# Will this change to a Trainium2 kernel pass its check?

The kernel runs 3 model parts in a row (falcon, hunyuan, whisper) on the 8 cores of one Trainium2 chip. It is written with Tile and Bass and kept as a source tree under src/, which a build step joins into one file. The check builds it, runs it in the instruction-level simulator with the race detector on, and compares the outputs with a reference. The source before the change passes.

## The change

~~~diff
--- a/src/common/ffn.py
+++ b/src/common/ffn.py
@@ -55,4 +55,13 @@
         if us == SENT:
             return
         yield us
+def lagged(gens, lag):
+    waiting = []
+    for gen in gens:
+        yield from until_sent(gen)
+        waiting.append(gen)
+        if len(waiting) > lag:
+            yield from waiting.pop(0)
+    for gen in waiting:
+        yield from gen
 
--- a/src/common/stream.py
+++ b/src/common/stream.py
@@ -42,6 +42,8 @@
             self.tiles[load.name] = tile
     def load(self, tile, src):
         self.env.nc.sync.dma_start(out=tile, in_=src)
+    def small(self, tile, src):
+        self.env.nc.gpsimd.dma_start(out=tile, in_=src)
     def side(self, load, at):
         tile = self.env.tile(load.name, load.shape, BF, at)
         for dst, src in load.parts:
@@ -53,7 +55,7 @@
     def take(self, name):
         assert name in self.tiles, f"{name} has no room yet; ring holds {[e[0] for e in self.live]}"
         return self.tiles[name]
-    def done(self, *names):
+    def done(self, *names, last=None):
         self.live = [e for e in self.live if e[0] not in names]
-        self.pump()
+        self.pump(last)
 
--- a/src/common/vectors.py
+++ b/src/common/vectors.py
@@ -1,38 +1,44 @@
 from src.common.types import BF, F32
-def columns(env, name, entries, span, temp, bank):
-    nc = env.nc
-    counts = [v.shape[0] // w for _, v, w in entries]
-    total = sum(counts)
-    assert total <= 128
-    raw = env.tile(name + "_raw", [total, 128], BF, temp)
-    out = env.tile(name + "_col", [128, total], F32, span)
-    if any(w < 128 for _, _, w in entries):
-        nc.vector.memset(raw[:], 0.0)
-    at, views = 0, {}
-    for (key, v, w), n in zip(entries, counts):
-        env.stream.load(raw[at:at + n, 0:w], v[:].rearrange("(k p) -> k p", p=w))
-        views[key] = out[:, at:at + n]
-        at += n
-    turned = env.bank(name + "_ps", [128, total], BF, bank)
-    nc.tensor.transpose(turned[:], raw[:], env.consts.ident[0:total, 0:total])
-    nc.vector.tensor_copy(out[:], turned[:])
-    return views
+class Columns:
+    def __init__(self, env, name, entries, temp):
+        self.env, self.name, self.entries = env, name, entries
+        self.counts = [v.shape[0] // w for _, v, w in entries]
+        self.total = sum(self.counts)
+        assert self.total <= 128
+        self.raw = env.tile(name + "_raw", [self.total, 128], BF, temp)
+        if any(w < 128 for _, _, w in entries):
+            env.nc.gpsimd.memset(self.raw[:], 0.0)
+        at = 0
+        for (_, v, w), n in zip(entries, self.counts):
+            env.stream.small(self.raw[at:at + n, 0:w], v[:].rearrange("(k p) -> k p", p=w))
+            at += n
+    def turn(self, span, bank):
+        env, nc = self.env, self.env.nc
+        out = env.tile(self.name + "_col", [128, self.total], F32, span)
+        ps = env.bank(self.name + "_ps", [128, self.total], BF, bank)
+        nc.tensor.transpose(ps[:], self.raw[:], env.consts.ident[0:self.total, 0:self.total])
+        nc.vector.tensor_copy(out[:], ps[:])
+        at, views = 0, {}
+        for (key, _, _), n in zip(self.entries, self.counts):
+            views[key] = out[:, at:at + n]
+            at += n
+        return views
 def row(env, name, v, span):
     n = v.shape[0]
     t = env.tile(name, [1, n], BF, span)
-    env.stream.load(t[:], v[:].unsqueeze(0))
+    env.stream.small(t[:], v[:].unsqueeze(0))
     return t
 def rows_of(env, name, vs, span):
     t = env.tile(name, [1, sum(v.shape[0] for v in vs)], BF, span)
     at = 0
     for v in vs:
-        env.stream.load(t[:, at:at + v.shape[0]], v[:].unsqueeze(0))
+        env.stream.small(t[:, at:at + v.shape[0]], v[:].unsqueeze(0))
         at += v.shape[0]
     return t
 def spread(env, name, v, p, span):
     n = v.shape[0]
     t = env.tile(name, [p, n], BF, span)
-    env.stream.load(t[:], v[:].unsqueeze(0).broadcast_to([p, n]))
+    env.stream.small(t[:], v[:].unsqueeze(0).broadcast_to([p, n]))
     return t
 def add_row(env, ps, bias, rows, start=True, stop=False):
     env.nc.tensor.matmul(ps, env.consts.ones[0:1, 0:rows], bias, start=start, stop=stop)
--- a/src/falcon/alibi.py
+++ b/src/falcon/alibi.py
@@ -6,7 +6,7 @@
     g.memset(plan.k[E:E + 2, :, :], 1.0)
     g.memset(plan.q[E:K_AUG, :, :], 0.0)
     slope = env.tile("f_slope", [HEADS, 1], BF, temp)
-    env.stream.load(slope[:], env.ins["falcon_slope"][:].unsqueeze(1))
+    env.stream.small(slope[:], env.ins["falcon_slope"][:].unsqueeze(1))
     pos = env.tile("f_pos", [HEADS, T], F32, temp)
     g.iota(pos[:], pattern=[[1, T]], base=0, channel_multiplier=0, allow_small_or_imprecise_dtypes=True)
     slope_f = env.tile("f_slope_f", [HEADS, 1], F32, temp)
--- a/src/falcon/ffn.py
+++ b/src/falcon/ffn.py
@@ -1,11 +1,11 @@
 from src.common import ffn
-from src.common.ffn import until_sent
+from src.common.ffn import lagged, until_sent
 from src.common.owners import OWN2, REST
 from src.common.types import ALU
 from src.falcon.config import KD, MH, NEXT_M, PIECE
 FIRST = ((0, 3), (3, 3), (6, 3), (9, 2))
 LATER = ((NEXT_M, 3), (NEXT_M + 3, 2))
-SLOT, SENDS, RECVS = 3 * OWN2 * 8 * 2, 4, 3
+SLOT, SENDS, RECVS = 3 * OWN2 * 8 * 2, 4, 4
 def up(env, cols, h, hid, banks):
     for m in range(MH):
         ffn.up(env, lambda k: env.stream.take(f"f_wup{k // 4 * 4}")[:, k % 4, 128 * m:128 * m + 128], KD, h, slice(0, 8), m, hid,
@@ -23,18 +23,13 @@
             self.env.nc.vector.tensor_tensor(self.y[rows, c], ps, self.x1[rows, c], ALU.add)
         return self.sums.run(pieces, m0, count, rows, close, *how)
     def first(self, *how):
-        behind = None
-        for m0, count in FIRST:
-            gen = self.run(self.next, m0, count, slice(0, OWN2), *how)
-            yield from until_sent(gen)
-            if behind:
-                yield from behind
-            behind = gen
+        gens = [self.run(self.next, m0, count, slice(0, OWN2), *how) for m0, count in FIRST]
+        yield from lagged(gens[:-1], 1)
+        yield from until_sent(gens[-1])
         self.env.fill(7.0)
-        yield from behind
+        yield from gens[-1]
     def later(self, *how):
-        for m0, count in LATER:
-            yield from self.run(self.next, m0, count, slice(0, OWN2), *how)
-        for m0 in (0, 8):
-            yield from self.run(self.rest, m0, 8, slice(OWN2, OWN2 + REST), *how)
+        gens = [self.run(self.next, m0, count, slice(0, OWN2), *how) for m0, count in LATER]
+        gens += [self.run(self.rest, m0, 8, slice(OWN2, OWN2 + REST), *how) for m0 in (0, 8)]
+        return lagged(gens, len(gens))
 
--- a/src/falcon/stages.py
+++ b/src/falcon/stages.py
@@ -2,7 +2,7 @@
 from src.common.order import merge, run
 from src.common.owners import BLOCKS, rows_in_order
 from src.common.types import BF, F32
-from src.common.vectors import columns, row, spread
+from src.common.vectors import Columns, row, spread
 from src.falcon import ffn, mix, qkv
 from src.falcon.alibi import constant_rows
 from src.falcon.attend import Attend
@@ -20,9 +20,8 @@
         env, plan, ins = self.env, self.plan, self.env.ins
         span = plan.rest.again()
         n1 = Norm1(env, span)
-        cols = self.cols = columns(env, "f_vec", [
-            ("g_a", ins["falcon_g_a"], 128), ("b_a", ins["falcon_b_a"], 128), ("b_q", ins["falcon_b_q"], 128),
-            ("b_k", ins["falcon_b_k"], 128), ("b_up", ins["falcon_b_up"], 128)], plan.small, span, 7)
+        vec = [(n, ins[f"falcon_{n}"], 128) for n in ("g_a", "b_a", "b_q", "b_k", "b_up")]
+        cols = self.cols = Columns(env, "f_vec", vec, span).turn(plan.small, 7)
         bv = row(env, "f_bv", ins["falcon_b_v"], plan.small)
         xs = [n1.fetch(0)]
         env.stream.pump("f_wq1")
@@ -88,6 +87,7 @@
         self.norm = Norm2(env, self.own, self.x1, self.gain, self.bias, plan.small, plan.rest.start + 4096)
         mix.project(env, self.all_mix, self.b_o, self.norm, (0, 1, 2, 3))
         self.norm.finish()
+        env.fill(6.0)
     def send(self):
         env = self.env
         span = self.plan.rest.again()
@@ -97,10 +97,14 @@
         self.slots = span.again_from()
         self.alls = [env.tile("f_h2all", [128, 8, KD, PIECE], BF, span) for _ in range(4)]
         mine = Span(self.plan.att.start + 12 * 1024, 4096)
-        for q in range(4):
+        self.norm.send(0, self.alls[0], mine, 4)
+        env.stream.hold(self.alls[0][:])
+        env.stream.done(*[f"f_wo1{r}" for r in range(8)], last=f"f_wup{KD - 4}")
+        for q in range(1, 4):
             self.norm.send(q, self.alls[q], mine, 4 + q % 2)
         env.stream.hold(self.alls[3][:])
-        env.stream.done(*[f"f_wo1{r}" for r in range(8)])
+        env.stream.pump()
+        env.fill(8.0)
     def up(self):
         env = self.env
         for h, hid in zip(self.alls, (self.hid_x[:, :, 0:256], self.hid_x[:, :, 256:512], self.hid_y, self.hid_b)):
--- a/src/hunyuan/ffn.py
+++ b/src/hunyuan/ffn.py
@@ -24,19 +24,19 @@
                              bias[:, m:m + 1], banks[(m * groups + g) % len(banks)])
             if last and m % 3 == 2:
                 env.stream.done(f"h_wup{m - 2}")
-    def down(self, bias, chunks, span, banks, sum_banks, stream=None):
+    def down(self, bias, chunks, recvs, span, banks, sum_banks, stream=None):
         env, n = self.env, self.n
-        size, slots = max(c for _, c in chunks) * n * 8 * 2, self.bytes.again() if len(chunks) > 1 else span
-        at = [slots.take(size) for _ in range(4 if len(chunks) > 1 else 2)]
-        half = len(at) // 2
-        sums = ffn.Sums(env, lambda m, c: env.stream.take(f"h_wdn{m // 2 * 2}")[:, m % 2, c], MH, bias, at[:half], at[half:])
+        size, sends = max(c for _, c in chunks) * n * 8 * 2, self.bytes.again() if len(chunks) > 1 else span
+        send_at = [sends.take(size) for _ in chunks]
+        recv_at = [recvs.take(size) for _ in range(recvs.left // size)]
+        sums = ffn.Sums(env, lambda m, c: env.stream.take(f"h_wdn{m // 2 * 2}")[:, m % 2, c], MH, bias, send_at, recv_at)
         temp = env.tile(self.name + "_yt", [n, 512], F32, span)
         def close(ps, c):
             t = temp[:, 0:c.stop - c.start]
             env.nc.vector.tensor_tensor(t, ps, self.gate[0:n, c], ALU.mult)
             env.nc.vector.tensor_tensor(self.y[:, c], t, self.x[0:n, c], ALU.add)
-        for m0, count in chunks:
-            yield from sums.run(self.pieces, m0, count, slice(0, n), close, banks, sum_banks, stream)
+        gens = [sums.run(self.pieces, m0, count, slice(0, n), close, banks, sum_banks, stream) for m0, count in chunks]
+        return gens[0] if len(gens) == 1 else ffn.lagged(gens, len(recv_at))
 ALL_CHUNKS = ((0, D // 128),)
 assert NEXT + MORE == 96 and CHUNKS
 
--- a/src/hunyuan/self_attn.py
+++ b/src/hunyuan/self_attn.py
@@ -3,12 +3,12 @@
 from src.hunyuan.config import E, M_ROW, MINE, OWN, T, TILES
 HALF = T // 2
 class SelfAttention:
-    def __init__(self, env, q, k, v, span):
+    def __init__(self, env, q, k, v, span, exps):
         self.env, self.q, self.k, self.v = env, q, k, v
         self.low, self.inv = ([env.tile(n, [128, TILES], F32, span) for _ in range(MINE)] for n in ("h_low", "h_inv"))
         self.pad = [env.tile("h_pad", [128, TILES, M_ROW + 2], BF, span) for _ in range(MINE)]
         self.rows = env.tile("h_rows", [128, TILES, MINE, E], BF, span)
-        self.p_at = [span.take(TILES * T * 2) for _ in range(2)]
+        self.p_at = [exps.take(TILES * T * 2) for _ in range(2)]
         for t in self.pad:
             env.nc.gpsimd.memset(t[:], 0.0)
     def row_max(self, head, bank_pairs):
--- a/src/hunyuan/stages.py
+++ b/src/hunyuan/stages.py
@@ -5,7 +5,7 @@
 from src.common.owners import BLOCKS, MORE, NEXT, rows_in_order
 from src.common.turn import turn_all
 from src.common.types import ALU, BF, F32
-from src.common.vectors import add_row, columns, row, rows_of
+from src.common.vectors import Columns, add_row, row, rows_of
 from src.hunyuan import cross, cross_kv, modulate, plan, qkv
 from src.hunyuan.config import (BLOCKS3, CHUNKS, D, E, EPS, HEADS, KD, M_ROW, MEM, MH, MINE, N4, OWN, ROOT, SCALE, T,
                                 TILES, V_W)
@@ -21,16 +21,18 @@
         env.stream.side(w_ckv, temp)
         self.text = cross_kv.inputs(env, temp)
         self.cond = modulate.inputs(env, temp)
+        self.vec = (Columns(env, "h_gain", [(n, ins[f"hunyuan_g_{n}"], E) for n in ("qn", "kn", "cqn", "ckn")], self.small),
+                    Columns(env, "h_bup", [("b", ins["hunyuan_b_up"], 128)], self.small))
         env.stream.side(w_mod, self.keep.start)
     def before(self, temp, banks):
-        env, ins, keep = self.env, self.env.ins, self.keep
+        env, keep = self.env, self.keep
         span = temp.sub(6 * 1024)
         temp = temp.sub(temp.left)
-        g = columns(env, "h_gain", [(n, ins[f"hunyuan_g_{n}"], E) for n in ("qn", "kn", "cqn", "ckn")], self.small, span, banks[0])
+        g = self.vec[0].turn(self.small, banks[0])
         for n in g:
             env.nc.vector.tensor_scalar_mul(g[n], g[n], ROOT * (SCALE if "q" in n else 1.0))
         self.gain = {n: v[0:E, :] for n, v in g.items()}
-        self.b_up = columns(env, "h_bup", [("b", ins["hunyuan_b_up"], 128)], self.small, span, banks[0])["b"]
+        self.b_up = self.vec[1].turn(self.small, banks[0])["b"]
         yield 0.1
         every = yield from modulate.compute(env, *self.cond, span, banks)
         self.k_all = env.tile("h_k_all", [E, 8, MINE, MEM], BF, keep)
@@ -49,6 +51,8 @@
     def attention(self, work):
         env, nc = self.env, self.env.nc
         span = work.again()
+        self.late_rows = [row(env, f"h_b{n}", env.ins[f"hunyuan_b_{n}"], span) for n in ("cq", "co", "down")]
+        later = span.at
         q, k = (env.tile(n, [128, MINE, T], BF, span) for n in ("h_q", "h_k"))
         v = env.tile("h_v", [128, TILES, MINE, V_W], BF, span)
         nc.gpsimd.memset(q[64:128, :, :], 0.0)
@@ -59,9 +63,10 @@
         all_mix = [env.tile("h_all_mix", [E, 8, OWN], BF, span) for _ in range(MINE)]
         self.x1 = env.tile("h_x1", [OWN, D], F32, work.end - D * 4)
         self.xb = env.tile("h_xb", [OWN, D], BF, work.end - D * 6)
-        self.work = Span(work.start, work.end - D * 6 - work.start)
-        project = qkv.Project(env, self.h, self.rows[0], (self.gain["qn"], self.gain["kn"]), q, k, v, span)
-        att = SelfAttention(env, q, k, v, span)
+        self.work = Span(later, work.end - D * 6 - later)
+        both = span.sub(2 * TILES * T * 2)
+        project = qkv.Project(env, self.h, self.rows[0], (self.gain["qn"], self.gain["kn"]), q, k, v, both.again())
+        att = SelfAttention(env, q, k, v, span, both.again())
         ps = project.multiply(0, (0, 1, 2, 3), 4)
         for pair in range(qkv.PAIRS):
             n = project.norm(pair, ps)
@@ -107,10 +112,10 @@
             nc.gpsimd.tensor_tensor(self.x1[:, c], temp[:, c], x[:, c], ALU.add)
         env.stream.done(*[f"h_wo{r}" for r in range(8)])
     def cross_attention(self):
-        env, ins, nc = self.env, self.env.ins, self.env.nc
+        env, nc = self.env, self.env.nc
         span = self.work.again()
         span.take(D * 4)
-        b_cq, b_co = (row(env, f"h_b{n}", ins[f"hunyuan_b_{n}"], span) for n in ("cq", "co"))
+        b_cq, b_co, self.b_down = self.late_rows
         x_t, mix_t = (env.tile(n, [128, KD, OWN], BF, span) for n in ("h_xt", "h_mixt"))
         q_t = env.tile("h_cq", [128, HEADS, OWN], BF, span)
         mix = env.tile("h_cmix", [OWN, HEADS, E], BF, span)
@@ -139,7 +144,6 @@
         cross.output(env, mix_t, lambda k: env.stream.take(names[k])[:, 0, :], b_co, names, take, (0, 1, 2))
     def norm3(self, span, temp):
         env, nc = self.env, self.env.nc
-        self.b_down = row(env, "h_bdn", env.ins["hunyuan_b_down"], span)
         self.next_t = env.tile("h_next_t", [128, KD, NEXT], BF, span)
         self.more_t = env.tile("h_more_t", [128, KD, MORE], BF, span)
         self.x_more = env.tile("h_x_more", [MORE, D], F32, span)
@@ -158,25 +162,25 @@
                 env.evac.affine(dst[:, k, :], parts[k // 6][:, k % 6, t0:t0 + n], self.mod[4][:, c], self.mod[3][:, c])
         nc.gpsimd.dma_start(out=self.x_more[:], in_=self.x1[NEXT:OWN, :])
     def feed_next(self, y, span, more, banks, sum_banks):
-        self.y_next = y
+        self.y_next, recvs = y, span.again()
         part = Part(self.env, "h_next", NEXT, self.x1, self.gates[1], y)
         part.gather(self.next_t, span)
         self.send_more(more)
         self.env.fill(5.0)
         run(part.up(self.b_up, 1, span, banks))
-        down = part.down(self.b_down, ALL_CHUNKS, span, banks, sum_banks)
+        down = part.down(self.b_down, ALL_CHUNKS, span.sub(MH * 2 * NEXT * 8 * 2), span, banks, sum_banks)
         run(until_sent(down))
-        self.env.filler.add(self.feed_more(more, (6, 7), (6, 7)))
+        self.env.filler.add(self.feed_more(more, recvs, (6, 7), (6, 7)))
         self.env.fill(5.0)
         run(down)
     def send_more(self, span):
         self.y_more = self.env.tile("h_y_more", [MORE, D], BF, span)
         self.more = Part(self.env, "h_more", MORE, self.x_more, self.gates[1], self.y_more)
         self.more.gather(self.more_t, span, "late")
-    def feed_more(self, span, banks, sum_banks):
+    def feed_more(self, span, recvs, banks, sum_banks):
         env = self.env
         yield from self.more.up(self.b_up, 2, span, banks, last=True)
-        yield from self.more.down(self.b_down, CHUNKS, span, banks, sum_banks, "late")
+        yield from self.more.down(self.b_down, CHUNKS, recvs, span, banks, sum_banks, "late")
         env.stream.done(*[f"h_wdn{m}" for m in range(0, MH, 2)])
         self.every = env.nc.dram_tensor("hunyuan_every", [8, OWN, D], BF, addr_space="Shared")
         env.exchange.run([(self.every[:, 0:NEXT, :], self.y_next[:], {"repeat": "R p f -> S R p f"}),
--- a/src/schedule.py
+++ b/src/schedule.py
@@ -41,7 +41,7 @@
         falcon.send()
         falcon.up()
         env.filler.finish()
-        env.filler.add(falcon.down_later((6, 7), (4, 5)))
+        env.filler.add(falcon.down_later((6, 7), (6, 7)))
         falcon.down_first(hand_over.again())
         hunyuan.attention_input(falcon.y[0:OWN, 0:D], Span(work.end - 12 * 1024, 12 * 1024), free.again())
         env.filler.finish()
@@ -49,20 +49,19 @@
         early = Span(falcon.plan.att.end, work.end - 12 * 1024 - falcon.plan.att.end)
         mems = early.sub(7680)
         whisper = Whisper(env, Span(work.start, free.end - work.start - 2560))
-        whisper.fetch(*spots)
-        env.filler.add(whisper.before((mems.start, mems.start + 2560), (mems.start + 5120, free.end - 2560), Span(spots[0] + 6400, 1792), (6, 7)))
+        whisper.fetch(*spots, Span(spots[0] + 6400, 1792))
+        env.filler.add(whisper.before((mems.start, mems.start + 2560), (mems.start + 5120, free.end - 2560), (6, 7)))
         early = Span(mems.end, early.end - mems.end)
         hunyuan.attention(early)
         hunyuan.cross_attention()
-        hunyuan.norm3(hunyuan.work.again(), Span(hunyuan.work.start + 44 * 1024, 6 * 1024))
-        falcon.store()
-        parts = Span(hunyuan.work.start + 11 * 1024, 40 * 1024)
+        hunyuan.norm3(hunyuan.work.again(), Span(hunyuan.work.start + 40 * 1024, 6 * 1024))
+        parts = Span(hunyuan.work.start + 8 * 1024, 40 * 1024)
         hunyuan.feed_next(env.tile("h_y_next", [NEXT, D], BF, hand_over.start), parts.sub(10752), parts, (0, 1, 2), (3, 4, 5))
         x_at = hand_over.start + D * 2
         x = env.tile("w_x", [WT, WD], BF, x_at)
         env.exchange.gather(x[:], hunyuan.y_next[:, 0:WD], "R p f -> S (R p) f")
         env.fill(5.0)
-        whisper.run(x, x_at, Span(hunyuan.keep.start, 8192 + 5760), Span(parts.end, work.end - parts.end))
+        whisper.run(x, x_at, falcon.store, Span(hunyuan.keep.start, 8192 + 5760), Span(parts.end, work.end - parts.end))
         env.filler.finish()
         hunyuan.store()
 
--- a/src/whisper/ffn.py
+++ b/src/whisper/ffn.py
@@ -6,7 +6,8 @@
     nc = env.nc
     width = MH * 64
     w = env.stream.take("w_wup")
-    hid = env.tile("w_hid", [T, 2 * width], BF, span)
+    hid_at = span.take(4 * width)
+    hid = env.tile("w_hid", [T, 2 * width], BF, hid_at)
     for n in range(2):
         c = slice(width * n, width * n + width)
         ps = env.bank("w_up_ps", [T, width], F32, banks[n])
@@ -16,6 +17,7 @@
         nc.scalar.activation(hid[:, c], ps[:], ACTF.Gelu_apprx_tanh)
     env.stream.done("w_wup")
     env.fill(1.0)
+    later = span.at
     hid_t = env.tile("w_hid_t", [128, MH, T], BF, span)
     turn_all(env, hid_t, hid, T, 128, MH, banks[2:3])
     w = env.stream.take("w_wdn")
@@ -32,8 +34,8 @@
     add_row(env, ps[:], b_down[:], T)
     for r in range(8):
         nc.tensor.matmul(ps[:], env.consts.ident[0:T, 0:T], recv[:, r, :], start=False, stop=r == 7)
-    mine = env.tile("w_sum", [T, SLICE], F32, span)
-    every = env.tile("w_every", [T, 8, SLICE], F32, span)
+    mine = env.tile("w_sum", [T, SLICE], F32, hid_at)
+    every = env.tile("w_every", [T, 8, SLICE], F32, later)
     nc.vector.tensor_copy(mine[:], ps[:])
     env.exchange.gather(every[:], mine[:])
     nc.vector.tensor_tensor(y[:], every[:].rearrange("p s c -> p (s c)"), x[:], ALU.add)
--- a/src/whisper/stages.py
+++ b/src/whisper/stages.py
@@ -1,6 +1,6 @@
 from src.common.norms import norm_turn
 from src.common.types import BF, F32
-from src.common.vectors import columns, row, rows_of
+from src.common.vectors import Columns, row, rows_of
 from src.whisper import cross, cross_kv, ffn, plan, self_attn, wide
 from src.whisper.config import D, E, EPS, G, HEADS, K_AUG, KD, MEM, R_TILES, SCALE, T, V_W
 class Whisper:
@@ -8,22 +8,23 @@
         self.env, self.keep = env, keep
         self.k_t = env.tile("w_ck_t", [128, HEADS, MEM], BF, keep)
         self.v = env.tile("w_cv", [128, R_TILES, HEADS, V_W], BF, keep)
-    def fetch(self, k_at, v_at):
-        for load, at in zip(plan.loads_before(self.env.ins), (k_at, v_at)):
-            self.env.stream.side(load, at)
-    def before(self, mem_at, mem_t_at, temp, banks):
+    def fetch(self, k_at, v_at, temp):
         env, ins = self.env, self.env.ins
+        for load, at in zip(plan.loads_before(ins), (k_at, v_at)):
+            env.stream.side(load, at)
         vec = [(n, ins[f"whisper_{n}"], 128) for n in ("g_a", "b_a", "g_c", "b_c", "g_m", "b_m")]
-        self.cols = columns(env, "w_vec", vec, self.keep, temp, banks[0])
-        cb = env.ins["whisper_b_ck"]
+        cb = ins["whisper_b_ck"]
+        self.vec = [Columns(env, "w_vec", vec, temp), Columns(env, "w_bck2", [("b", cb[0:256], 128)], temp),
+                    Columns(env, "w_bck1", [("b", cb[256:G], 64)], temp)]
+        self.b_cv = row(env, "w_bcv", ins["whisper_b_cv"], temp)
+    def before(self, mem_at, mem_t_at, banks):
+        env = self.env
+        self.cols, two, one = (v.turn(self.keep, banks[0]) for v in self.vec)
         b_ck = env.tile("w_bck", [128, 3], F32, self.keep)
-        two = columns(env, "w_bck2", [("b", cb[0:256], 128)], self.keep, temp, banks[0])["b"]
-        one = columns(env, "w_bck1", [("b", cb[256:G], 64)], self.keep, temp, banks[0])["b"]
-        env.nc.vector.tensor_copy(b_ck[:, 0:2], two)
-        env.nc.vector.tensor_copy(b_ck[:, 2:3], one)
-        b_cv = row(env, "w_bcv", ins["whisper_b_cv"], temp)
-        yield from cross_kv.run(env, b_cv, b_ck[:], self.k_t, self.v, mem_at, mem_t_at, banks)
-    def run(self, x, y_at, keep, span):
+        env.nc.vector.tensor_copy(b_ck[:, 0:2], two["b"])
+        env.nc.vector.tensor_copy(b_ck[:, 2:3], one["b"])
+        yield from cross_kv.run(env, self.b_cv, b_ck[:], self.k_t, self.v, mem_at, mem_t_at, banks)
+    def run(self, x, y_at, quiet, keep, span):
         env, ins, nc, cols = self.env, self.env.ins, self.env.nc, self.cols
         x1 = env.tile("w_x1", [T, D], F32, keep)
         b_cq, b_up, b_down = (row(env, f"w_b{n}", ins[f"whisper_b_{n}"], keep) for n in ("cq", "up", "down"))
@@ -56,6 +57,7 @@
         env.fill(1.0)
         self_attn.to_rows(env, q_t, ps[0], SCALE, t, 4)
         env.fill(1.0)
+        quiet()
         cross.attend(env, q_t, self.k_t, self.v, mix, t, 1, 4, (0, 4), 5)
         t = temp.again()
         every = wide.gather_mix(env, mix, t, 4)
~~~

## Review

This read asks how Sums.run takes its send and receive slots, and what until_sent leaves pending when generators are interleaved by lagged.

~~~text
$ cat -n src/common/ffn.py | sed -n '1,57p'
1	from src.common.order import pe_us
2	from src.common.types import ACTF, BF, F32
3	from src.common.vectors import add_row
4	SENT = 0.0
5	def up(env, weight, kd, h, cores, m, hid, bias, bank):
6	    nc, t = env.nc, h.shape[3]
7	    n = cores.stop - cores.start
8	    ps = env.bank("up_ps", [128, n, t], F32, bank)
9	    for k in range(kd):
10	        nc.tensor.matmul(ps[:], weight(k), h[:, cores, k, :], start=k == 0, stop=k == kd - 1)
11	    nc.scalar.activation(hid[:, m, :], ps[:].rearrange("p r t -> p (r t)"), ACTF.Gelu_apprx_tanh, bias=bias)
12	    return pe_us(kd * n * t)
13	def down(env, weight, mh, hid, bank):
14	    ps = env.bank("dn_ps", [128, hid.shape[2]], F32, bank)
15	    for m in range(mh):
16	        env.nc.tensor.matmul(ps[:], weight(m), hid[:, m, :], start=m == 0, stop=m == mh - 1)
17	    return ps
18	def swap(env, recv, send, stream=None):
19	    flat = "p r j t -> p r (j t)"
20	    env.exchange.all_to_all(recv[:].rearrange(flat), send[:].rearrange(flat), stream=stream)
21	def total(env, recv, bias, rows, bank):
22	    nc, count, n = env.nc, recv.shape[2], rows.stop - rows.start
23	    ps = env.bank("sum_ps", [128, 128 * count], F32, bank)
24	    add_row(env, ps[rows, :], bias, n)
25	    for j in range(count):
26	        for r in range(8):
27	            nc.tensor.matmul(ps[rows, 128 * j:128 * j + 128], recv[:, r, j, :], env.consts.ident[:],
28	                             start=False, stop=j == count - 1 and r == 7)
29	    return ps[rows, :]
30	class Sums:
31	    def __init__(self, env, weight, mh, bias, send_at, recv_at):
32	        self.env, self.weight, self.mh, self.bias = env, weight, mh, bias
33	        self.send_at, self.recv_at, self.n = send_at, recv_at, 0
34	    def run(self, pieces, m0, count, rows, close, banks, sum_banks, stream=None):
35	        env, t, n = self.env, rows.stop - rows.start, 0
36	        send = env.tile("send", [128, 8, count, t], BF, self.send_at[self.n % len(self.send_at)])
37	        recv = env.tile("recv", [128, 8, count, t], BF, self.recv_at[self.n % len(self.recv_at)])
38	        self.n += 1
39	        for j in range(count):
40	            c = slice(128 * (m0 + j), 128 * (m0 + j) + 128)
41	            for hid, place, view in pieces:
42	                ps = down(env, lambda m: self.weight(m, c), self.mh, hid, banks[n % len(banks)])
43	                n += 1
44	                env.evac.copy(place(send, j), view(ps[:]))
45	                yield pe_us(self.mh * hid.shape[2])
46	        swap(env, recv, send, stream)
47	        yield SENT
48	        for j in range(0, count, 4):
49	            k = min(4, count - j)
50	            c = slice(128 * (m0 + j), 128 * (m0 + j + k))
51	            close(total(env, recv[:, :, j:j + k, :], self.bias[:, c], rows, sum_banks[(j // 4) % len(sum_banks)]), c)
52	            yield pe_us(8 * k * 128)
53	def until_sent(gen):
54	    for us in gen:
55	        if us == SENT:
56	            return
57	        yield us
~~~

src/common/ffn.py lines 36 to 52 showed both tiles of a chunk are made before its matmuls, the recv slot turning by modulo, and the close after SENT. This read asks how the filler interleaves generators with the main line and in what order fill and finish run.

~~~text
$ cat -n src/common/order.py | sed -n '1,30p'
1	from collections import deque
2	def run(gen):
3	    for _ in gen:
4	        pass
5	def merge(main, other, ahead=0):
6	    gens = [other] * ahead + [main]
7	    for g in gens:
8	        next(g, None)
9	    live = [main, other]
10	    while live:
11	        for g in list(live):
12	            if next(g, live) is live:
13	                live.remove(g)
14	class Fill:
15	    def __init__(self):
16	        self.queue = deque()
17	    def add(self, gen):
18	        self.queue.append(gen)
19	    def fill(self, us):
20	        while self.queue and us > 0:
21	            took = next(self.queue[0], None)
22	            if took is None:
23	                self.queue.popleft()
24	            else:
25	                us -= took
26	    def finish(self, count=None):
27	        for _ in range(len(self.queue) if count is None else count):
28	            run(self.queue.popleft())
29	def pe_us(columns, matmuls=0):
30	    return columns / 1950.0 + 0.003 * matmuls
~~~

This read asks which spans the stages receive in src/schedule.py.

~~~text
$ cat -n src/schedule.py | sed -n '1,67p'
1	from src.common.arena import Arena, Span
2	from src.common.consts import Consts
3	from src.common.env import Env
4	from src.common.evac import Evac
5	from src.common.exchange import Exchange
6	from src.common.order import Fill
7	from src.common.owners import NEXT
8	from src.common.stream import Stream
9	from src.common.types import BF, ENG
10	from src.falcon import plan as falcon_plan
11	from src.falcon.stages import Falcon
12	from src.hunyuan import plan as hunyuan_plan
13	from src.hunyuan.config import D, OWN
14	from src.hunyuan.stages import Hunyuan
15	from src.whisper import plan as whisper_plan
16	from src.whisper.config import D as WD, T as WT
17	from src.whisper.stages import Whisper
18	SBUF = 212736
19	CONST, HAND, KEEP, RING = 2560, 5632, 27 * 1024, 60 * 1024
20	def run(tc, ins, outs):
21	    pools = tc.sbuf_pool(name="sbuf", bufs=1), tc.psum_pool(name="psum", bufs=1)
22	    with pools[0] as sbuf, pools[1] as psum, tc.manual_schedule(engines={ENG.SP, ENG.PE}):
23	        env = Env(tc, ins, outs, Arena(sbuf, psum))
24	        span = Span(0, SBUF, "sbuf")
25	        env.consts = Consts(env, span.sub(CONST, "constants"))
26	        env.exchange, env.evac = Exchange(env), Evac(env)
27	        env.stream = Stream(env, span.sub(RING, "ring"))
28	        hand_over = span.sub(HAND, "hand-over")
29	        keep = span.sub(KEEP, "what does not depend on the layer before")
30	        work = span.sub(span.left, "work")
31	        env.stream.plan(falcon_plan.qkv_loads(ins) + falcon_plan.out_loads(ins))
32	        env.stream.plan(falcon_plan.ffn_loads(ins) + hunyuan_plan.loads(ins))
33	        env.stream.plan(whisper_plan.loads(ins))
34	        env.filler = Fill()
35	        falcon, hunyuan = Falcon(env, work.again()), Hunyuan(env, keep)
36	        falcon.projections()
37	        falcon.attention(hunyuan.fetch)
38	        free = Span(falcon.plan.att.start, 16896)
39	        env.filler.add(hunyuan.before(free.again(), (6, 7)))
40	        falcon.output()
41	        falcon.send()
42	        falcon.up()
43	        env.filler.finish()
44	        env.filler.add(falcon.down_later((6, 7), (4, 5)))
45	        falcon.down_first(hand_over.again())
46	        hunyuan.attention_input(falcon.y[0:OWN, 0:D], Span(work.end - 12 * 1024, 12 * 1024), free.again())
47	        env.filler.finish()
48	        spots = falcon.plan.att.end - 8 * 1024, work.end - 8 * 1024
49	        early = Span(falcon.plan.att.end, work.end - 12 * 1024 - falcon.plan.att.end)
50	        mems = early.sub(7680)
51	        whisper = Whisper(env, Span(work.start, free.end - work.start - 2560))
52	        whisper.fetch(*spots)
53	        env.filler.add(whisper.before((mems.start, mems.start + 2560), (mems.start + 5120, free.end - 2560), Span(spots[0] + 6400, 1792), (6, 7)))
54	        early = Span(mems.end, early.end - mems.end)
55	        hunyuan.attention(early)
56	        hunyuan.cross_attention()
57	        hunyuan.norm3(hunyuan.work.again(), Span(hunyuan.work.start + 44 * 1024, 6 * 1024))
58	        falcon.store()
59	        parts = Span(hunyuan.work.start + 11 * 1024, 40 * 1024)
60	        hunyuan.feed_next(env.tile("h_y_next", [NEXT, D], BF, hand_over.start), parts.sub(10752), parts, (0, 1, 2), (3, 4, 5))
61	        x_at = hand_over.start + D * 2
62	        x = env.tile("w_x", [WT, WD], BF, x_at)
63	        env.exchange.gather(x[:], hunyuan.y_next[:, 0:WD], "R p f -> S (R p) f")
64	        env.fill(5.0)
65	        whisper.run(x, x_at, Span(hunyuan.keep.start, 8192 + 5760), Span(parts.end, work.end - parts.end))
66	        env.filler.finish()
67	        hunyuan.store()
~~~

src/schedule.py line 22 shows SP and PE keep program order. This read asks what sizes plan.small, att and rest have.

~~~text
$ cat -n src/falcon/plan.py | sed -n '1,24p'
1	from src.common.stream import rows
2	from src.common.types import ALL, BF
3	from src.falcon.config import HEADS, KD, MH, T, TILES, V_W
4	SPEC = {
5	    "falcon_w_q": (None, ALL), "falcon_w_k": (None, ALL), "falcon_w_v": (None, ALL),
6	    "falcon_b_q": (ALL,), "falcon_b_k": (ALL,), "falcon_b_v": (ALL,), "falcon_slope": (ALL,),
7	    "falcon_w_up": (None, ALL), "falcon_b_up": (ALL,), "falcon_w_down": (ALL, None),
8	}
9	def qkv_loads(ins):
10	    return [rows(f"f_w{w}{part}", ins[f"falcon_w_{w}"], part * 1024, 8) for w in "qkv" for part in range(2)]
11	def out_loads(ins):
12	    return [rows(f"f_wo{p}{r}", ins["falcon_w_o"], 256 * r + 128 * p, 1) for p in range(2) for r in range(8)]
13	def ffn_loads(ins):
14	    up = [rows(f"f_wup{k}", ins["falcon_w_up"], 128 * k, 4) for k in range(0, KD, 4)]
15	    return up + [rows(f"f_wdn{m}", ins["falcon_w_down"], 128 * m, 2) for m in range(0, MH, 2)]
16	class Plan:
17	    def __init__(self, env, work):
18	        self.small = work.sub(10 * 1024, "falcon small")
19	        self.att = work.sub(25088, "falcon att")
20	        self.rest = work.sub(work.left, "falcon rest")
21	        att = self.att.again()
22	        self.q = env.tile("f_q", [128, HEADS, T], BF, att)
23	        self.k = env.tile("f_k", [128, HEADS, T], BF, att)
24	        self.v = env.tile("f_v", [128, TILES, HEADS, V_W], BF, att)
~~~

This grep asks for the constants of every config and of owners, which fix slot sizes and chunk counts.

~~~text
$ grep -rnE '^[A-Z][A-Z0-9_, ]* = |^CHUNKS|^ +\(|assert' src
src/hunyuan/stages.py:183:                          (self.every[:, NEXT:OWN, :], self.y_more[:], {"repeat": "R p f -> S R p f"})], "late")
src/hunyuan/cross.py:65:    assert HEADS * E == D
src/hunyuan/config.py:2:T, D, HID = 768, 1408, 6144
src/hunyuan/config.py:3:OWN, TILES = OWN2, 6
src/hunyuan/config.py:4:HEADS, E = 16, 88
src/hunyuan/config.py:5:MINE = 2
src/hunyuan/config.py:6:KD, MH = D // 128, HID // 8 // 128
src/hunyuan/config.py:7:MEM, MEM_D = 256, 1024
src/hunyuan/config.py:8:KM = MEM_D // 128
src/hunyuan/config.py:9:EPS = 1e-6
src/hunyuan/config.py:10:SCALE = 0.106600358
src/hunyuan/config.py:11:ROOT = float(E) ** 0.5
src/hunyuan/config.py:12:N4 = D // 4
src/hunyuan/config.py:13:BLOCKS3 = ((0, 512), (512, 512), (1024, 384))
src/hunyuan/config.py:14:CHUNKS = ((0, 3), (3, 3), (6, 3), (9, 2))
src/hunyuan/config.py:15:M_ROW = 96
src/hunyuan/config.py:16:V_W = E + 2
src/hunyuan/modulate.py:4:WIDTH = 6 * D // 8
src/hunyuan/modulate.py:5:PART = WIDTH // 3
src/hunyuan/plan.py:4:SPEC = {
src/hunyuan/plan.py:19:    assert KD * 128 == D
src/hunyuan/self_attn.py:4:HALF = T // 2
src/hunyuan/ffn.py:40:ALL_CHUNKS = ((0, D // 128),)
src/hunyuan/ffn.py:41:assert NEXT + MORE == 96 and CHUNKS
src/hunyuan/qkv.py:6:QK = 2 * MINE * E
src/hunyuan/qkv.py:7:PAIRS = 3
src/whisper/stages.py:69:        assert K_AUG == E + 2
src/whisper/cross.py:34:    assert MEM == 128 * R_TILES
src/whisper/config.py:1:T, D, HID = 96, 1280, 5120
src/whisper/config.py:2:HEADS, E = 5, 64
src/whisper/config.py:3:G = HEADS * E
src/whisper/config.py:4:KD, MH = D // 128, HID // 8 // 128
src/whisper/config.py:5:MEM = 1536
src/whisper/config.py:6:R_TILES = MEM // 128
src/whisper/config.py:7:HALF = MEM // 2
src/whisper/config.py:8:EPS = 1e-5
src/whisper/config.py:9:SCALE = 0.125
src/whisper/config.py:10:N4 = D // 4
src/whisper/config.py:11:CHUNKS = ((0, 128), (128, 128), (256, 64))
src/whisper/config.py:12:K_AUG = 66
(94 lines in all)
~~~

This read asks where cross_attention, norm3 and feed_next place their tiles in the second half of src/hunyuan/stages.py, from the output projection to the feed-forward stages.

~~~text
$ cat -n src/hunyuan/stages.py | sed -n '91,170p'
91	        ps = [env.bank("h_y_ps", [OWN, width], F32, b) for b, (_, width) in enumerate(BLOCKS3)]
92	        def add(r, i, n, stop):
93	            at, width = BLOCKS3[n]
94	            nc.tensor.matmul(ps[n][:], all_mix[i][:, r, :], env.stream.take(f"h_wo{r}")[:, i, at:at + width], start=False, stop=stop)
95	        for n, (at, width) in enumerate(BLOCKS3):
96	            add_row(env, ps[n][:], self.rows[1][:, at:at + width], OWN)
97	        for r in range(8):
98	            for n in range(3):
99	                add(r, 0, n, False)
100	        env.fill(2.0)
101	        for n, (at, width) in enumerate(BLOCKS3):
102	            for r in range(8):
103	                add(r, 1, n, r == 7)
104	            c = slice(at, at + width)
105	            nc.vector.tensor_tensor(temp[:, c], ps[n][:], gate[:, c], ALU.mult)
106	            nc.vector.tensor_tensor(self.xb[:, c], temp[:, c], x[:, c], ALU.add)
107	            nc.gpsimd.tensor_tensor(self.x1[:, c], temp[:, c], x[:, c], ALU.add)
108	        env.stream.done(*[f"h_wo{r}" for r in range(8)])
109	    def cross_attention(self):
110	        env, ins, nc = self.env, self.env.ins, self.env.nc
111	        span = self.work.again()
112	        span.take(D * 4)
113	        b_cq, b_co = (row(env, f"h_b{n}", ins[f"hunyuan_b_{n}"], span) for n in ("cq", "co"))
114	        x_t, mix_t = (env.tile(n, [128, KD, OWN], BF, span) for n in ("h_xt", "h_mixt"))
115	        q_t = env.tile("h_cq", [128, HEADS, OWN], BF, span)
116	        mix = env.tile("h_cmix", [OWN, HEADS, E], BF, span)
117	        self.stats = env.tile("h_n3_st", [OWN, 3, 6], F32, span)
118	        temp = span.sub(15 * 1024)
119	        for k0, count in ((0, 4), (4, 4), (8, 3)):
120	            turn_all(env, x_t[:, k0:k0 + count, :], self.xb[:, 128 * k0:], OWN, 128, count, (4, 5))
121	        cross.queries(env, x_t, b_cq, self.gain["cqn"], q_t, temp.again(), (0, 1, 2, 3), (4, 5))
122	        att = cross.Attend(env, q_t, self.k_all, self.v_all, mix, temp.again())
123	        flat, done = mix[:].rearrange("p h e -> p (h e)"), 0
124	        att.scores(0, 0)
125	        for g in range(HEADS // 4):
126	            if g + 1 < HEADS // 4:
127	                att.scores(g + 1, 2 * ((g + 1) % 2))
128	            env.fill(1.5)
129	            att.sums(g, 4, 5)
130	            upto = (g + 1) * N4 // 128
131	            turn_all(env, mix_t[:, done:upto, :], flat[:, 128 * done:], OWN, 128, upto - done, (4,))
132	            done = upto
133	        def take(n, ps):
134	            at, width = BLOCKS3[n]
135	            c = slice(at, at + width)
136	            nc.vector.tensor_tensor(self.x1[:, c], ps, self.x1[:, c], ALU.add)
137	            nc.vector.bn_stats(self.stats[:, n, :], self.x1[:, c])
138	        names = [f"h_wco{k}" for k in range(KD)]
139	        cross.output(env, mix_t, lambda k: env.stream.take(names[k])[:, 0, :], b_co, names, take, (0, 1, 2))
140	    def norm3(self, span, temp):
141	        env, nc = self.env, self.env.nc
142	        self.b_down = row(env, "h_bdn", env.ins["hunyuan_b_down"], span)
143	        self.next_t = env.tile("h_next_t", [128, KD, NEXT], BF, span)
144	        self.more_t = env.tile("h_more_t", [128, KD, MORE], BF, span)
145	        self.x_more = env.tile("h_x_more", [MORE, D], F32, span)
146	        mv, inv = env.tile("h_n3_mv", [OWN, 2], F32, temp), env.tile("h_n3_inv", [OWN, 1], F32, temp)
147	        xn = env.tile("h_n3_xn", [OWN, D], BF, temp)
148	        nc.vector.bn_aggr(mv[:], self.stats[:])
149	        inv_sqrt(env, inv[:], mv[:, 1:2], EPS, temp, "h_n3")
150	        normalize(env, xn[:], self.x1[:], mv[:, 0:1], inv[:])
151	        env.fill(5.0)
152	        parts = [env.bank("h_n3_ps", [128, 6, OWN], BF, b) for b in (4, 5)]
153	        for k in range(KD):
154	            nc.tensor.transpose(parts[k // 6][:, k % 6, :], xn[:, 128 * k:128 * k + 128], env.consts.ident[0:OWN, 0:OWN])
155	        for dst, t0, n in ((self.next_t, 0, NEXT), (self.more_t, NEXT, MORE)):
156	            for k in range(KD):
157	                c = slice(k, k + 1)
158	                env.evac.affine(dst[:, k, :], parts[k // 6][:, k % 6, t0:t0 + n], self.mod[4][:, c], self.mod[3][:, c])
159	        nc.gpsimd.dma_start(out=self.x_more[:], in_=self.x1[NEXT:OWN, :])
160	    def feed_next(self, y, span, more, banks, sum_banks):
161	        self.y_next = y
162	        part = Part(self.env, "h_next", NEXT, self.x1, self.gates[1], y)
163	        part.gather(self.next_t, span)
164	        self.send_more(more)
165	        self.env.fill(5.0)
166	        run(part.up(self.b_up, 1, span, banks))
167	        down = part.down(self.b_down, ALL_CHUNKS, span, banks, sum_banks)
168	        run(until_sent(down))
169	        self.env.filler.add(self.feed_more(more, (6, 7), (6, 7)))
170	        self.env.fill(5.0)
~~~

This grep asks for each fill, finish and filler call in src, and for the constants of owners and Falcon.

~~~text
$ grep -rnE '\.fill\(|filler|^(MH|KD|PIECE|OWN2|REST|NEXT|MORE|NEXT_M|BLOCKS|T, D|HEADS|KD, MH|D)\b.*=|^ENG|stream\.(hold|pump)' src
src/hunyuan/stages.py:48:        env.stream.hold(self.h[:])
src/hunyuan/stages.py:72:                env.fill(3.0)
src/hunyuan/stages.py:79:        env.fill(2.0)
src/hunyuan/stages.py:85:        env.fill(1.0)
src/hunyuan/stages.py:100:        env.fill(2.0)
src/hunyuan/stages.py:128:            env.fill(1.5)
src/hunyuan/stages.py:151:        env.fill(5.0)
src/hunyuan/stages.py:165:        self.env.fill(5.0)
src/hunyuan/stages.py:169:        self.env.filler.add(self.feed_more(more, (6, 7), (6, 7)))
src/hunyuan/stages.py:170:        self.env.fill(5.0)
src/hunyuan/cross.py:29:        env.fill(2.5)
src/hunyuan/config.py:2:T, D, HID = 768, 1408, 6144
src/hunyuan/config.py:4:HEADS, E = 16, 88
src/hunyuan/config.py:6:KD, MH = D // 128, HID // 8 // 128
src/whisper/stages.py:45:        env.fill(2.0)
src/whisper/stages.py:49:        env.fill(5.0)
src/whisper/stages.py:56:        env.fill(1.0)
src/whisper/stages.py:58:        env.fill(1.0)
src/whisper/stages.py:62:        env.fill(5.0)
src/whisper/cross.py:14:        env.fill(1.0)
src/whisper/cross.py:21:    env.fill(1.0)
src/whisper/config.py:1:T, D, HID = 96, 1280, 5120
src/whisper/config.py:2:HEADS, E = 5, 64
src/whisper/config.py:4:KD, MH = D // 128, HID // 8 // 128
src/whisper/ffn.py:18:    env.fill(1.0)
src/whisper/ffn.py:30:    env.fill(5.0)
src/schedule.py:34:        env.filler = Fill()
src/schedule.py:39:        env.filler.add(hunyuan.before(free.again(), (6, 7)))
src/schedule.py:43:        env.filler.finish()
src/schedule.py:44:        env.filler.add(falcon.down_later((6, 7), (4, 5)))
src/schedule.py:47:        env.filler.finish()
src/schedule.py:53:        env.filler.add(whisper.before((mems.start, mems.start + 2560), (mems.start + 5120, free.end - 2560), Span(spots[0] + 6400, 1792), (6, 7)))
src/schedule.py:64:        env.fill(5.0)
src/schedule.py:66:        env.filler.finish()
src/common/owners.py:1:NEXT, MORE, REST = 12, 84, 32
src/common/owners.py:2:OWN2 = NEXT + MORE
src/common/owners.py:3:BLOCKS = ((0, NEXT, 0), (NEXT, MORE, 8 * NEXT), (OWN2, REST, 8 * OWN2))
src/common/env.py:5:        self.consts = self.stream = self.exchange = self.evac = self.filler = None
src/common/env.py:7:        self.filler.fill(us)
src/common/types.py:7:ENG = mybir.EngineType
(54 lines in all)
~~~

This grep asks which pages describe when a tile with a fixed offset takes over overlapping bytes, and what ends the older tile.

~~~text
$ grep -rnE 'overlap|offset=|first write|releas|superseded|another tensor' docs
(library or docs, not printed)
~~~

This read asks which bytes and banks the Hunyuan feed-forward part uses, where the change keeps one send slot per chunk.

~~~text
$ cat -n src/hunyuan/ffn.py | sed -n '1,41p'
1	from src.common import ffn
2	from src.common.owners import MORE, NEXT
3	from src.common.types import ALU, BF, F32
4	from src.hunyuan.config import CHUNKS, D, KD, MH
5	class Part:
6	    def __init__(self, env, name, n, x, gate, y):
7	        self.env, self.name, self.n, self.x, self.gate, self.y = env, name, n, x, gate, y
8	    def gather(self, mine, span, stream=None):
9	        env = self.env
10	        self.bytes = span.sub(9 * KD * self.n * 2)
11	        self.h = env.tile(self.name + "_hall", [128, 8, KD, self.n], BF, self.bytes.start)
12	        env.exchange.gather(self.h[:].rearrange("p r k t -> p r (k t)"), mine[:].rearrange("p k t -> p (k t)"), stream=stream)
13	    def up(self, bias, groups, span, banks, last=False):
14	        env, n = self.env, 8 // groups
15	        self.hid = env.tile(self.name + "_hid", [128, MH, 8 * self.n], BF, span)
16	        cores = [slice(n * g, n * g + n) for g in range(groups)]
17	        hids = [self.hid[:, :, c.start * self.n:c.stop * self.n] for c in cores]
18	        self.pieces = [(hid, lambda send, j, c=c: send[:, c, j, :], lambda ps: ps.rearrange("p (r t) -> p r t", t=self.n))
19	                       for c, hid in zip(cores, hids)]
20	        for m in range(MH):
21	            w = env.stream.take(f"h_wup{m // 3 * 3}")
22	            for g in range(groups):
23	                yield ffn.up(env, lambda k: w[:, k, 128 * (m % 3):128 * (m % 3) + 128], KD, self.h, cores[g], m, hids[g],
24	                             bias[:, m:m + 1], banks[(m * groups + g) % len(banks)])
25	            if last and m % 3 == 2:
26	                env.stream.done(f"h_wup{m - 2}")
27	    def down(self, bias, chunks, span, banks, sum_banks, stream=None):
28	        env, n = self.env, self.n
29	        size, slots = max(c for _, c in chunks) * n * 8 * 2, self.bytes.again() if len(chunks) > 1 else span
30	        at = [slots.take(size) for _ in range(4 if len(chunks) > 1 else 2)]
31	        half = len(at) // 2
32	        sums = ffn.Sums(env, lambda m, c: env.stream.take(f"h_wdn{m // 2 * 2}")[:, m % 2, c], MH, bias, at[:half], at[half:])
33	        temp = env.tile(self.name + "_yt", [n, 512], F32, span)
34	        def close(ps, c):
35	            t = temp[:, 0:c.stop - c.start]
36	            env.nc.vector.tensor_tensor(t, ps, self.gate[0:n, c], ALU.mult)
37	            env.nc.vector.tensor_tensor(self.y[:, c], t, self.x[0:n, c], ALU.add)
38	        for m0, count in chunks:
39	            yield from sums.run(self.pieces, m0, count, slice(0, n), close, banks, sum_banks, stream)
40	ALL_CHUNKS = ((0, D // 128),)
41	assert NEXT + MORE == 96 and CHUNKS
~~~

The docs grep pointed to docs/trainium-docs/programming-models/02-tile.md lines 48 to 61. Two hazards stand out: Part.down gives lag 2 over 2 recv slots, so chunk 2 is sent into slot 0 before chunk 0 closes; and h_more_hid may meet h_x1. What does Tile do when the older tile is read later?

~~~text
$ cat -n docs/trainium-docs/programming-models/02-tile.md | sed -n '44,80p'
(library or docs, not printed)
~~~

Lines 48 to 62 of 02-tile.md showed that a first write waits for the last use of older tiles, so recv reuse delays a swap. The h_more_hid bytes 187136 to 195200 meet h_x1 at 194816. Does the filler already reach feed_more there, given the yields of whisper cross_kv?

~~~text
$ cat -n src/whisper/cross_kv.py | sed -n '1,46p'
1	from src.common.turn import turn_all
2	from src.common.types import BF, F32
3	from src.common.vectors import add_row
4	from src.whisper.config import CHUNKS, D, E, G, HALF, HEADS, KD, R_TILES
5	def run(env, b_cv, b_ck, k_t, v, mem_at, mem_t_at, banks):
6	    nc, ins, tiles = env.nc, env.ins, R_TILES // 2
7	    nc.gpsimd.memset(k_t[E:E + 2, :, :], 1.0)
8	    nc.gpsimd.memset(v[:], 1.0)
9	    w_ck, w_cv = env.stream.take("w_wck"), env.stream.take("w_wcv")
10	    mems, turned = {}, {}
11	    def fetch(j):
12	        if j < tiles:
13	            mems[j] = env.tile("w_mem", [128, D], BF, mem_at[j % 2])
14	            env.stream.load(mems[j][:], ins["whisper_mem"][128 * j:128 * j + 128, :])
15	    def turn(j):
16	        if j < tiles:
17	            turned[j] = env.tile("w_mem_t", [128, KD, 128], BF, mem_t_at[j % 2])
18	            turn_all(env, turned[j], mems[j], 128, 128, KD, banks[0:1])
19	            fetch(j + 2)
20	    fetch(0)
21	    fetch(1)
22	    yield 0.3
23	    turn(0)
24	    yield 0.7
25	    for j in range(tiles):
26	        turn(j + 1)
27	        yield 0.7
28	        mem_t, cols = turned[j], slice(128 * j, 128 * j + 128)
29	        ps = env.bank("w_cv_ps", [128, G], F32, banks[1])
30	        add_row(env, ps[:], b_cv[:], 128)
31	        for k in range(KD):
32	            nc.tensor.matmul(ps[:], mem_t[:, k, :], w_cv[:, k, :], start=False, stop=k == KD - 1)
33	        env.evac.copy(v[:, j, :, 0:E], ps[:].rearrange("p (h e) -> p h e", h=HEADS))
34	        yield 1.7
35	        for c, (at, width) in enumerate(CHUNKS):
36	            ps = env.bank("w_ck_ps", [128, 128], F32, banks[c % 2])
37	            for k in range(KD):
38	                nc.tensor.matmul(ps[0:width, :], w_ck[:, k, at:at + width], mem_t[:, k, :], start=k == 0, stop=k == KD - 1)
39	            for i in range(width // E):
40	                p = slice(E * i, E * i + E)
41	                env.evac.affine(k_t[0:E, at // E + i, cols], ps[p, :], 1.0, b_ck[p, c:c + 1])
42	            yield 0.7
43	    half = R_TILES // 2
44	    moves = [(k_t[0:E, i, HALF:], k_t[0:E, i, 0:HALF]) for i in range(HEADS)]
45	    moves.append((v[:, half:, :, :].rearrange("p j h e -> p (j h e)"), v[:, 0:half, :, :].rearrange("p j h e -> p (j h e)")))
46	    env.exchange.swap_pair(moves, "pair")
~~~

This read asks how many fills cross.queries makes before feed_next, as the filler queue is consumed in order.

~~~text
$ cat -n src/hunyuan/cross.py | sed -n '1,65p'
1	from src.common.norms import head_norm
2	from src.common.order import run
3	from src.common.softmax import weigh
4	from src.common.turn import turn_all
5	from src.common.types import ACTF, ALU, AX, BF, F32
6	from src.common.vectors import add_row
7	from src.hunyuan.config import BLOCKS3, D, E, EPS, HEADS, KD, MEM, N4, OWN, V_W
8	class Dense:
9	    def __init__(self, env, weight, bias, blocks, banks):
10	        self.env, self.weight, self.blocks = env, weight, blocks
11	        self.ps = [env.bank("h_y_ps", [OWN, width], F32, b) for b, (_, width) in zip(banks, blocks)]
12	        for ps, (at, width) in zip(self.ps, blocks):
13	            add_row(env, ps[:], bias[:, at:at + width], OWN)
14	    def add(self, n, k, lhs, stop):
15	        at, width = self.blocks[n]
16	        self.env.nc.tensor.matmul(self.ps[n][:], lhs, self.weight(k)[:, at:at + width], start=False, stop=stop)
17	def queries(env, x_t, bias, gain, q_t, span, banks, turn_banks):
18	    names = [f"h_wcq{k}" for k in range(KD)]
19	    dense = Dense(env, lambda k: env.stream.take(names[k])[:, 0, :], bias, [(N4 * n, N4) for n in range(4)], banks)
20	    qn = env.tile("h_cqn", [OWN, HEADS, E], BF, span)
21	    for half in range(2):
22	        for k in range(KD):
23	            for n in (2 * half, 2 * half + 1):
24	                dense.add(n, k, x_t[:, k, :], k == KD - 1)
25	            if half:
26	                env.stream.done(names[k])
27	        head_norm(env, qn[:, 8 * half:8 * half + 8, :], [dense.ps[n][:] for n in (2 * half, 2 * half + 1)], 4, E, EPS, span.sub(3328), "h_cq")
28	    for half in range(2):
29	        env.fill(2.5)
30	        h = slice(8 * half, 8 * half + 8)
31	        turn_all(env, q_t[:, h, :], qn[:, h, :].rearrange("p h e -> p (h e)"), OWN, E, 8, turn_banks[half:half + 1], scale=gain)
32	class Attend:
33	    def __init__(self, env, q_t, k_all, v_all, mix, span):
34	        self.env, self.q_t, self.k_all, self.v_all, self.mix = env, q_t, k_all, v_all, mix
35	        self.low, self.inv = (env.tile(n, [OWN, HEADS], F32, span) for n in ("h_clow", "h_cinv"))
36	        self.p = env.tile("h_cp", [OWN, HEADS, MEM], BF, span)
37	        self.p_t = env.tile("h_cpt", [128, HEADS, 2, OWN], BF, span)
38	    def scores(self, g, bank):
39	        env, nc = self.env, self.env.nc
40	        ps = env.bank("h_cs_ps", [OWN, 4, MEM], F32, bank)
41	        for i in range(4):
42	            h = 4 * g + i
43	            nc.tensor.matmul(ps[:, i, :], self.q_t[0:E, h, :], self.k_all[:, h // 2, h % 2, :], start=True, stop=True)
44	        nc.vector.tensor_reduce(self.low[:, 4 * g:4 * g + 4], ps[:], AX.X, ALU.max, negate=True)
45	        for i in range(4):
46	            h = 4 * g + i
47	            nc.scalar.activation(self.p[:, h, :], ps[:, i, :], ACTF.Exp, bias=self.low[:, h:h + 1])
48	    def sums(self, g, turn_bank, out_bank):
49	        env, h = self.env, slice(4 * g, 4 * g + 4)
50	        turn_all(env, self.p_t[:, h, :, :].rearrange("p h j t -> p (h j) t"), self.p[:, h, :].rearrange("p h r -> p (h r)"), OWN, 128, 8, [turn_bank])
51	        run(weigh(env, lambda h: [((j, h), self.p_t[:, h, j, :]) for j in range(2)],
52	                  lambda jh: self.v_all[:, jh[1] // 2, jh[0], jh[1] % 2, 0:E + 1], h, E, self.mix[:, h, :], self.inv[:, h], out_bank))
53	def output(env, mix_t, weight, bias, names, take, banks):
54	    dense = Dense(env, weight, bias, BLOCKS3, banks)
55	    early = KD - 3
56	    for k in range(early):
57	        for n in range(3):
58	            dense.add(n, k, mix_t[:, k, :], False)
59	        env.stream.done(names[k])
60	    for n in range(3):
61	        for k in range(early, KD):
62	            dense.add(n, k, mix_t[:, k, :], k == KD - 1)
63	        take(n, dense.ps[n][:])
64	    env.stream.done(*names[early:])
65	    assert HEADS * E == D
~~~

src/whisper/cross_kv.py showed yields of 0.3, 0.7 and six times 4.5, which is 28.0. The fills before line 170 of src/hunyuan/stages.py sum to 3+2+1+2+2.5+2.5+6+5+5 = 29.0, and a fill's overrun is not deducted from the next one, so feed_more likely takes the fill at line 170. The remaining question is whether the h_more_hid and h_x1 overlap closes a cycle.

## Verdict

1. The change moves parts to hunyuan.work.start + 8192 and starts hunyuan.work 3*2816 = 8448 bytes later. work.start = 132608 + 7680 + 8448 = 148736, so parts starts at 156928.
2. h_more_hid: 156928 + 10752 + 2816 (h_y_more) + 16640 (gather bytes) = 187136, size 6*672*2 = 8064, end 195200. h_x1 starts at early.end - 5632 = 200448 - 5632 = 194816. They share 384 bytes. Before, parts began at 151552, so hid ended at 189824 and nothing met.
3. Tile makes the first write of h_more_hid wait for the last use of h_x1, the close of the h_next part. That close needs total's matmuls on PE.
4. fill(5.0) at src/hunyuan/stages.py:170 stands before run(down). At 11*4*84/1950 = 1.895 per yield it emits three up groups on banks 6, 7, 6. The third needs bank 6, which the first activation frees by writing h_more_hid. PE keeps program order, so total stands behind it: a cycle.
5. Sums with lag 2 over 10752 // 4032 = 2 recv slots: swap 2 waits for close 0, whose PE work does not need swap 2; closed. Falcon has 4 slots for 4 later chunks; closed.
6. The early hunyuan.before, the Whisper constants, the later store and w_sum stay open, weighed lower.

Forecast: deadlock.

## The check

~~~text
tile_stack_falcon_hunyuan_whisper.py: 45 modules, 1801 lines
E   concourse.bass_interp.DeadlockException: Deadlock detected!
E   Tile w_bqkv_6465 (needed by I-6466, InstDMACopy from src/common/stream.py:46) is waiting for a slot of tag 'offset=197888 bytes=1920 bufs=1 align_bytes=32' of pool 'sbuf' (bufs=1); live tiles on the bytes of that tag's free slots: h_x1_3848.
E   Tile w_bo_6469 (needed by I-6470, InstDMACopy from src/common/stream.py:46) is waiting for a slot of tag 'offset=199808 bytes=2560 bufs=1 align_bytes=32' of pool 'sbuf' (bufs=1); live tiles on the bytes of that tag's free slots: h_x1_3848.
E   Tile w_wo02_6502 (needed by I-6503, InstDMACopy from src/common/stream.py:44) is waiting for a slot of tag 'offset=32512 bytes=2560 bufs=1 align_bytes=32' of pool 'sbuf' (bufs=1); live tiles on the bytes of that tag's free slots: h_wup0_4739.
E   Tile recv_6732 (needed by I-6886, InstRemoteDMABroadcastHostgenTriggerAnt from src/common/exchange.py:9) is waiting for a slot of tag 'offset=156928 bytes=4032 bufs=1 align_bytes=32' of pool 'sbuf' (bufs=1); live tiles on the bytes of that tag's free slots: recv_6181.
E   Tile h_more_hid_6274 (needed by I-6287, InstActivation from src/common/ffn.py:11) is waiting for a slot of tag 'offset=187136 bytes=8064 bufs=1 align_bytes=32' of pool 'sbuf' (bufs=1); live tiles on the bytes of that tag's free slots: h_x1_3848.
E   Tile up_ps_6301 (needed by I-6302, InstMatmult from src/common/ffn.py:10) is waiting for a slot of tag 'offset=12288 bytes=2048 bufs=1 align_bytes=32' of pool 'psum' (bufs=1); all of that tag's slots are held by up_ps_6275.
E   If the tiles on a line above must be live at the same time, raise bufs= for their tag or give some of them another tag.
E   If tiles on the same bytes must be live at the same time, give one of them other bytes, for example with offset= or a larger ring window.
Core 0 deadlocked waiting for tile slot w_bqkv_6465 (space=SB, bytes=245760, tag=Some("offset=197888 bytes=1920 bufs=1 align_bytes=32_sbuf_95")) in I-6466
Core 0 deadlocked waiting for tile slot w_bqkv_6465 (space=SB, bytes=245760, tag=Some("offset=197888 bytes=1920 bufs=1 align_bytes=32_sbuf_95")) in I-6467
Core 0 deadlocked waiting for tile slot w_bqkv_6465 (space=SB, bytes=245760, tag=Some("offset=197888 bytes=1920 bufs=1 align_bytes=32_sbuf_95")) in I-6468
Core 0 deadlocked waiting for tile slot w_bo_6469 (space=SB, bytes=327680, tag=Some("offset=199808 bytes=2560 bufs=1 align_bytes=32_sbuf_95")) in I-6470
Core 0 deadlocked waiting for tile slot w_wo02_6502 (space=SB, bytes=327680, tag=Some("offset=32512 bytes=2560 bufs=1 align_bytes=32_sbuf_95")) in I-6503
Core 0 deadlocked waiting for tile slot recv_6732 (space=SB, bytes=516096, tag=Some("offset=156928 bytes=4032 bufs=1 align_bytes=32_sbuf_95")) in I-6886
Core 0 deadlocked waiting for tile slot h_more_hid_6274 (space=SB, bytes=1032192, tag=Some("offset=187136 bytes=8064 bufs=1 align_bytes=32_sbuf_95")) in I-6287
Core 0 deadlocked waiting for tile slot up_ps_6301 (space=PSUM, bytes=262144, tag=Some("offset=12288 bytes=2048 bufs=1 align_bytes=32_psum_98")) in I-6302
Core 0 deadlocked waiting for tile slot h_more_hid_6274 (space=SB, bytes=1032192, tag=Some("offset=187136 bytes=8064 bufs=1 align_bytes=32_sbuf_95")) in I-6300
(cores stuck: [0]; every core's waits and its program are in check.log)
1 failed
~~~

## Finding the cause

The check confirmed the cycle: h_more_hid at offset 187136 waits for h_x1, and up_ps at bank 6 waits behind it. norm3 takes 288 + 1856 + 5632 = 7776 bytes from work.start, so 7808 is free for parts. Does moving parts down by 384 bytes let the build order everything and the run pass?

The message names h_more_hid (offset 187136, 8064 bytes, end 195200) waiting at its first activation for h_x1, and up_ps on bank 6 waiting for the earlier up_ps. h_x1 starts at 194816, so 384 bytes are shared. The fill(5.0) before run(down) in feed_next emits three up groups on banks 6, 7, 6. The third matmul group waits for the first activation, that one for the last read of h_x1 in the h_next close, and that close for total's matmuls, which stand later on PE in program order. The change set it off in src/schedule.py with parts at hunyuan.work.start + 8 * 1024, while hunyuan.work itself now starts 8448 bytes later, behind late_rows: parts begins at 156928 instead of 151552.

~~~diff
--- a/src/schedule.py
+++ b/src/schedule.py
@@ -55,7 +55,7 @@
         hunyuan.attention(early)
         hunyuan.cross_attention()
         hunyuan.norm3(hunyuan.work.again(), Span(hunyuan.work.start + 40 * 1024, 6 * 1024))
-        parts = Span(hunyuan.work.start + 8 * 1024, 40 * 1024)
+        parts = Span(hunyuan.work.start + 7808, 40 * 1024)
         hunyuan.feed_next(env.tile("h_y_next", [NEXT, D], BF, hand_over.start), parts.sub(10752), parts, (0, 1, 2), (3, 4, 5))
         x_at = hand_over.start + D * 2
         x = env.tile("w_x", [WT, WD], BF, x_at)
~~~

parts starts at 156544, 32 bytes above the end of h_x_more at 156512, and h_more_hid ends at 194816, exactly where h_x1 starts. The slot cycle named in the message should be gone. The kernel likely builds and passes, with the open hazards of the Whisper constants and the deferred store not expected to fire.

~~~text
tile_stack_falcon_hunyuan_whisper.py: 45 modules, 1801 lines
Relative error of output 0 in the simulator: 4.642e-03
Relative error of output 1 in the simulator: 5.015e-03
Relative error of output 2 in the simulator: 6.546e-03
1 passed
~~~

## Why

In src/schedule.py the change started parts at byte 156928, which put h_more_hid at 187136 to 195200, while h_x1 starts at 194816. In feed_next of src/hunyuan/stages.py, fill(5.0) emits up groups on banks 6, 7 and 6 before run(down). The third waits for bank 6, held until the first activation writes h_more_hid; that write waits for h_x1, whose last read, in the h_next close, needs matmuls later on PE, which keeps program order. The build reported both waits. Moving parts down by 384 bytes, the only edit, gave a pass; no run moved the fill. In these runs, with up groups emitted before run(down), the build stopped when h_more_hid reached 384 bytes into h_x1, and held when h_more_hid ended at or below the start of h_x1.

Read before the verdict: src/common/ffn.py:1-57, src/common/order.py:1-30, src/schedule.py:1-67, src/falcon/plan.py:1-24, src/hunyuan/stages.py:91-170, src/hunyuan/ffn.py:1-41, docs/trainium-docs/programming-models/02-tile.md:44-80, src/whisper/cross_kv.py:1-46, src/hunyuan/cross.py:1-65.
